# Will this change to a Trainium2 kernel pass its check?

The kernel runs 3 model parts in a row (aimv2, helium, llama1b) on the 8 cores of one Trainium2 chip. It is written with Tile and Bass and kept as a source tree under src/, which a build step joins into one file. The check builds it, runs it in the instruction-level simulator with the race detector on, and compares the outputs with a reference. The source before the change passes.

## The change

~~~diff
--- a/src/aimv2/attend.py
+++ b/src/aimv2/attend.py
@@ -1,3 +1,4 @@
+from src.aimv2 import config
 from src.common import consts, evac, pe, softmax
 def scores(nc, A, L, R, i):
     for part in (("a_kT", 0), ("a_kT", 1), ("a_qT", i // 2)):
@@ -30,6 +31,7 @@
     out = A.f32(bank)[:, (i % 2) * 128:(i % 2) * 128 + 128]
     return L.pe.up(pe.group(nc, out, ((A["a_v"][:, j, :], A["a_pT"][:, j, tok]) for j in range(4))))
 def hand_over(nc, A, L, R, h, bank, at):
-    out = A["a_mixT"][:, :].rearrange("p (s i t) -> p i s t", s=8, i=4)[:, 2 * h:2 * h + 2, :, :]
-    evac.leave(nc, A, L, R, "dve", bank, at, out, A.f32(bank)[:, 0:256].rearrange("p (i s t) -> p i s t", i=2, s=8))
+    for c in range(2):
+        out = A["a_mixT"][:, :].rearrange("p (s j t) -> p j s t", s=8, j=4)[:, config.BLOCKS.index(2 * h + c), :, :]
+        evac.leave(nc, A, L, R, "dve", bank, at, out, A.f32(bank)[:, c * 128:c * 128 + 128].rearrange("p (s t) -> p s t", s=8))
 
--- a/src/aimv2/close.py
+++ b/src/aimv2/close.py
@@ -17,9 +17,9 @@
     n = output.factor(nc, A, L, R, A[f"a_sq{h}"], A[f"a_rs{h}"][:, :], at, 1024, config.NEXT_EPS)
     L.act.hold(nc.vector, n)
     L.dve.hold(nc.vector, L.dve.n)
-    t, w = 16 - 16 * h, 16 + 16 * h
-    L.dve.up(nc.vector.tensor_tensor(out=A[f"a_u{h}"][:, :, :], in0=A[f"a_y{h}"][:, :, t:t + w],
-                                     in1=A[f"a_rs{h}"][:, t:t + w].unsqueeze(1).to_broadcast((128, 8, w)), op=ALU.mult))
+    w = 32 - 16 * h
+    L.dve.up(nc.vector.tensor_tensor(out=A[f"a_u{h}"][:, :, :], in0=A[f"a_y{h}"][:, :, 0:w],
+                                     in1=A[f"a_rs{h}"][:, 0:w].unsqueeze(1).to_broadcast((128, 8, w)), op=ALU.mult))
     L.dve.last(A[f"a_u{h}"])
 def rows(nc, A, L, R, h):
     n = {}
--- a/src/aimv2/config.py
+++ b/src/aimv2/config.py
@@ -2,6 +2,7 @@
 EPS = 1e-5
 NEXT_EPS = 1e-6
 SCALE = 0.088388348
+BLOCKS = (1, 2, 3, 0)
 F_CHUNKS = ((0, 128), (128, 128), (256, 96))
 TENSORS = [
     ("a_x", (128, 4, 1024), BF), ("a_xr", (64, 1024), BF), ("a_g2", (128, 2, 8), BF), ("a_g", (128, 2, 8), F32),
@@ -19,7 +20,7 @@
         (f"a_hm{_h}", (128, 8, 32), BF), (f"a_hmT{_h}", (128, 8, 8, 32), BF),
         (f"a_sil{_h}", (128, 3, 256), BF), (f"a_hid{_h}", (128, 3, 256), BF),
         (f"a_y{_h}", (128, 8, 32), BF), (f"a_sq{_h}", (128, 8, 32), BF), (f"a_rs{_h}", (128, 32), F32),
-        (f"a_u{_h}", (128, 8, 16 + 16 * _h), BF), (f"a_uT{_h}", (128, 8, 8, 16 + 16 * _h), BF), (f"a_rows{_h}", (32, 2, 1024), BF),
+        (f"a_u{_h}", (128, 8, 32 - 16 * _h), BF), (f"a_uT{_h}", (128, 8, 8, 32 - 16 * _h), BF), (f"a_rows{_h}", (32, 2, 1024), BF),
     ]
     for _p in range(2):
         TENSORS += [(f"a_yp{_h}{_p}", (128, 8, 4, 32), BF), (f"a_rp{_h}{_p}", (128, 8, 4, 32), BF)]
--- a/src/aimv2/loads.py
+++ b/src/aimv2/loads.py
@@ -1,4 +1,5 @@
 from concourse import bass
+from src.aimv2 import config
 from src.common import consts
 def interleaved(w):
     return w[:, :].rearrange("(p k) m -> p k m", k=8)
@@ -16,8 +17,8 @@
            part=A["a_wo"][:, 4 * g:4 * g + 4, :], key=("a_wo", g))
 def second(nc, A, W, ins, pid):
     x = ins["aimv2_x"]
-    for i in range(4):
-        W.load("a_xr", x[bass.ds(pid * 16 + 128 * i, 16), :], part=A["a_xr"][i * 16:(i + 1) * 16, :], key=("a_xr", i))
+    for j, block in enumerate(config.BLOCKS):
+        W.load("a_xr", x[bass.ds(pid * 16 + 128 * block, 16), :], part=A["a_xr"][j * 16:(j + 1) * 16, :], key=("a_xr", j))
 def third(nc, A, W, ins, table):
     W.load("a_wg", interleaved(ins["aimv2_w_gate"]))
     W.load("a_wu", interleaved(ins["aimv2_w_up"]))
--- a/src/aimv2/stages.py
+++ b/src/aimv2/stages.py
@@ -99,15 +99,12 @@
     with K.section(f"aimv2_rows{h}") as (nc, A, L, W, R):
         closing.rows(nc, A, L, R, h)
         L.ends(A, pe=f"a_y{h} consts")
-    if h == 0:
-        K.X.move(K.A["h_x20"][:, 0, :], K.A["a_rows0"][16:32, :, :].rearrange("t c n -> t (c n)"), rearrange="R t (S n) -> S (R t) n",
-                 sizes=dict(S=8))
-    else:
-        K.X.move(K.A["h_x21"][:, :, :], K.A["a_rows1"][:, :, :].rearrange("t c n -> t (c n)"),
-                 rearrange="R (i t) (S n) -> S (R t) i n", sizes=dict(i=2, t=16, S=8))
+    blocks = 2 - h
+    K.X.move(K.A[f"h_x2{h}"][:, :, :], K.A[f"a_rows{h}"][0:16 * blocks, :, :].rearrange("t c n -> t (c n)"),
+             rearrange="R (i t) (S n) -> S (R t) i n", sizes=dict(i=blocks, t=16, S=8))
 def result(K, h):
-    y0, rows = K.A["a_y0A"], K.A[f"a_rows{h}"]
+    y0, rows, blocks = K.A["a_y0A"], K.A[f"a_rows{h}"], config.BLOCKS[2 * h:2 * h + 2]
     def pairs(r):
-        return [(y0[16 * r:16 * r + 16, 2 * h + i, :], rows[16 * i:16 * i + 16, 0, :]) for i in range(2)]
-    K.X.to_first(y0[:, 2 * h:2 * h + 2, :], pairs)
+        return [(y0[16 * r:16 * r + 16, block, :], rows[16 * j:16 * j + 16, 0, :]) for j, block in enumerate(blocks)]
+    K.X.to_first([y0[:, block, :] for block in blocks], pairs)
 
--- a/src/common/exchange.py
+++ b/src/common/exchange.py
@@ -34,7 +34,7 @@
                 self.handle.remote_dma(dst, src, remote_sem=arrived, local_sem=read, pid=to.peer_pid,
                                        routing_id=to.peer_routing_id, dma_engine_mask=to.peer_dma_mask)
             if rank == 0:
-                self.handle.wait_inc(arrived, total, acquire=[out])
+                self.handle.wait_inc(arrived, total, acquire=out)
         sent.append(pairs)
     def close(self):
         self.settle("last")
--- a/src/helium/config.py
+++ b/src/helium/config.py
@@ -6,7 +6,7 @@
     ("h_fq", (128, 8, 256), BF), ("h_fk", (128, 8, 128), BF), ("h_fv", (128, 8, 128), BF),
     ("h_cs", (128, 2, 3, 64), BF), ("h_cs2", (128, 2, 3, 64, 2), BF), ("h_csT", (128, 2, 384), BF),
     ("h_qb", (128, 4, 384), BF), ("h_t2", (128, 3, 384), BF), ("h_qr", (128, 3, 384), BF),
-    ("h_v", (128, 3, 128), BF), ("h_x20", (128, 1, 256), BF), ("h_x21", (128, 2, 256), BF),
+    ("h_v", (128, 3, 128), BF), ("h_x20", (128, 2, 256), BF), ("h_x21", (128, 1, 256), BF),
     ("h_scout", (128, 2, 16), BF), ("h_scoutA", (128, 8, 2, 16), BF), ("h_x3", (128, 2, 16), BF), ("h_x3A", (128, 8, 2, 16), BF),
 ]
 for _i in range(3):
--- a/src/helium/output.py
+++ b/src/helium/output.py
@@ -11,11 +11,11 @@
     L.dve.last(A["h_x3"])
     L.pe.last(A["h_wo"], A["h_scoutA"], A["h_x20"], A["consts"])
 def block(nc, A, L, R, i):
-    bank, x2 = R.take(nc.tensor), A["h_x21" if i else "h_x20"]
+    bank, x2 = R.take(nc.tensor), A[f"h_x2{i // 2}"]
     out = A.f32(bank)[:, 0:256]
     n = L.pe.up(pe.group(nc, out, ((A[f"h_mixA{i}"][:, j // 2, j % 2, :], A["h_wo"][:, j, :]) for j in range(16))))
     L.pe.hold(nc.vector, n)
-    L.dve.up(nc.vector.tensor_tensor(out=A[f"h_y1{i}"][:, :], in0=out, in1=x2[:, max(i - 1, 0), :], op=ALU.add))
+    L.dve.up(nc.vector.tensor_tensor(out=A[f"h_y1{i}"][:, :], in0=out, in1=x2[:, i % 2, :], op=ALU.add))
     R.free(bank, L.dve)
     L.dve.last(A[f"h_y1{i}"], x2)
     L.pe.last(A["h_wo"], A[f"h_mixA{i}"])
--- a/src/helium/qkv.py
+++ b/src/helium/qkv.py
@@ -1,20 +1,14 @@
 from src.common import consts, evac, pe
 HEADS = (("h_fk", 0), ("h_fq", 0), ("h_fq", 128), ("h_fv", 0))
-def pair(nc, A, L, R, part, first, on):
-    w, u = 128 * (1 + part), A[f"a_uT{part}"]
+def pair(nc, A, L, R, i, first, on):
+    u, t, tok = A[f"a_uT{i // 2}"], 16 * (i % 2), slice(i * 128, (i + 1) * 128)
     bank = R.take(nc.tensor)
+    psum = A.f32(bank)[:, 0:256].rearrange("p (c t) -> p c t", c=2)
     for c in range(2):
         name, at = HEADS[first + c]
-        out = A.f32(bank)[:, c * w:(c + 1) * w].rearrange("p (r t) -> p r t", r=8)
-        last = pe.group(nc, out, ((A[name][:, k, at:at + 128], u[:, :, k, :]) for k in range(8)))
-    n = L.pe.up(last)
-    for c in range(2):
-        dst = A["h_qb"][:, first + c, 128 * part:128 * part + w]
-        src = A.f32(bank)[:, c * w:(c + 1) * w]
-        evac.leave(nc, A, L, R, on, bank, n, dst.rearrange("p (i r t) -> p r i t", r=8, t=16),
-                   src.rearrange("p (r i t) -> p r i t", r=8, t=16))
-def values(nc, A, L, R, part):
-    blocks = (0,) if part == 0 else (1, 2)
-    evac.turned(nc, A, L, R, "act", [A["h_qb"][:, 3, i * 128:(i + 1) * 128] for i in blocks], consts.get(A, "ident"),
-                128, 128, A["h_v"][:, blocks[0]:blocks[-1] + 1, :], "p (i e) -> p i e", e=128)
+        last = pe.group(nc, psum[:, c, :].rearrange("p (r t) -> p r t", r=8),
+                        ((A[name][:, k, at:at + 128], u[:, :, k, t:t + 16]) for k in range(8)))
+    evac.leave(nc, A, L, R, on, bank, L.pe.up(last), A["h_qb"][:, first:first + 2, tok], psum)
+def values(nc, A, L, R, i):
+    evac.turned(nc, A, L, R, "act", [A["h_qb"][:, 3, i * 128:(i + 1) * 128]], consts.get(A, "ident"), 128, 128, A["h_v"][:, i, :])
 
--- a/src/helium/rope.py
+++ b/src/helium/rope.py
@@ -1,22 +1,17 @@
 from concourse import mybir
 from src.common import consts
 ALU = mybir.AluOpType
-def turn(nc, A, L, R, part):
-    w = 128 * (1 + part)
-    tok = slice(128 * part, 128 * part + w)
+def turn(nc, A, L, R, i):
+    tok = slice(i * 128, (i + 1) * 128)
     qb, t2, qr = (A[n][:, 0:3, tok] for n in ("h_qb", "h_t2", "h_qr"))
-    cos, sin = A["h_csT"][:, 0, tok], A["h_csT"][:, 1, tok]
-    groups = ((0, 3),) if part == 0 else ((0, 2), (2, 3))
-    banks = []
-    for a, b in groups:
-        bank = R.take(nc.tensor)
-        out = A.f32(bank)[:, 0:(b - a) * w].rearrange("p (h t) -> p h t", h=b - a)
-        banks.append((a, b, out, bank, L.pe.up(nc.tensor.matmul(out, consts.get(A, "swap"), qb[:, a:b, :], start=True, stop=True))))
-    L.dve.up(nc.vector.tensor_tensor(out=qr, in0=qb, in1=cos.unsqueeze(1).to_broadcast((128, 3, w)), op=ALU.mult))
-    for a, b, out, bank, n in banks:
-        L.pe.hold(nc.vector, n)
-        n = L.dve.up(nc.vector.tensor_tensor(out=t2[:, a:b, :], in0=out, in1=sin.unsqueeze(1).to_broadcast((128, b - a, w)), op=ALU.mult))
-        R.free(bank, L.dve)
+    cos, sin = (A["h_csT"][:, c, tok].unsqueeze(1).to_broadcast((128, 3, 128)) for c in range(2))
+    bank = R.take(nc.tensor)
+    psum = A.f32(bank)[:, 0:384].rearrange("p (h t) -> p h t", h=3)
+    n = L.pe.up(nc.tensor.matmul(psum, consts.get(A, "swap"), qb, start=True, stop=True))
+    L.dve.up(nc.vector.tensor_tensor(out=qr, in0=qb, in1=cos, op=ALU.mult))
+    L.pe.hold(nc.vector, n)
+    n = L.dve.up(nc.vector.tensor_tensor(out=t2, in0=psum, in1=sin, op=ALU.mult))
+    R.free(bank, L.dve)
     L.dve.hold(nc.vector, n)
     L.dve.up(nc.vector.tensor_tensor(out=qr, in0=qr, in1=t2, op=ALU.add))
 
--- a/src/helium/stages.py
+++ b/src/helium/stages.py
@@ -1,15 +1,15 @@
 from src.helium import attend as attention
 from src.helium import output as projection
 from src.helium import qkv, rope
-def project(K, p):
-    with K.section(f"helium_qkv{p}") as (nc, A, L, W, R):
+def project(K, i):
+    with K.section(f"helium_qkv{i}") as (nc, A, L, W, R):
         for first in (0, 2):
-            qkv.pair(nc, A, L, R, p, first, "dve" if first else "act")
-        L.ends(A, pe=f"a_uT{p} h_fq h_fk h_fv", act="h_qb", dve="h_qb")
-def turn(K, p):
-    with K.section(f"helium_rope{p}") as (nc, A, L, W, R):
-        rope.turn(nc, A, L, R, p)
-        qkv.values(nc, A, L, R, p)
+            qkv.pair(nc, A, L, R, i, first, "dve" if first else "act")
+        L.ends(A, pe=f"a_uT{i // 2} h_fq h_fk h_fv", act="h_qb", dve="h_qb")
+def turn(K, i):
+    with K.section(f"helium_rope{i}") as (nc, A, L, W, R):
+        rope.turn(nc, A, L, R, i)
+        qkv.values(nc, A, L, R, i)
         L.ends(A, pe="h_qb consts", act="h_v", dve="h_qb h_t2 h_qr h_csT")
 def scores(K, i):
     with K.section(f"helium_scores{i}") as (nc, A, L, W, R):
@@ -29,8 +29,6 @@
         L.ends(A, pe=f"h_v h_pT{i}")
     if i == 0:
         K.X.move(K.A["h_scoutA"][:, :, :, :], K.A["h_scout"][:, :, :], repeat="R p h t -> S p R h t")
-    else:
-        send(K, i)
 def send(K, i):
     K.X.move(K.A[f"h_mixA{i}"][:, :, :, :], K.A[f"h_mix{i}"][:, :, :], repeat="R p h t -> S p R h t")
 def scout(K):
@@ -41,5 +39,5 @@
     with K.section(f"helium_output{i}") as (nc, A, L, W, R):
         projection.block(nc, A, L, R, i)
     y1 = K.A[f"h_y1A{i}"]
-    K.X.to_first(y1[:, :, :], lambda r: [(y1[:, r, :], K.A[f"h_y1{i}"][:, :])])
+    K.X.to_first([y1[:, :, :]], lambda r: [(y1[:, r, :], K.A[f"h_y1{i}"][:, :])])
 
--- a/src/llama1b/stages.py
+++ b/src/llama1b/stages.py
@@ -51,7 +51,7 @@
 def output(K):
     with K.section("llama1b_output") as (nc, A, L, W, R):
         projection.parts(nc, A, L, R)
-    K.X.to_first(K.A["l_rp"][:, :], lambda r: [(K.A["l_rp"][16 * r:16 * r + 16, :], K.A["l_yp"][:, :])])
+    K.X.to_first([K.A["l_rp"][:, :]], lambda r: [(K.A["l_rp"][16 * r:16 * r + 16, :], K.A["l_yp"][:, :])])
 def total(K):
     with K.section("llama1b_total") as (nc, A, L, W, R):
         projection.total(nc, A, L, R, projection.residual(nc, A, L, R))
--- a/src/schedule.py
+++ b/src/schedule.py
@@ -28,43 +28,46 @@
         helium.turn_weights(K, 0)
         helium.mix(K, 0)
         aimv2.close(K)
+        helium.project(K, 1)
+        helium.turn(K, 1)
         aimv2.rows(K, 1)
+        helium.scores(K, 1)
+        helium.divide(K, 1)
+        helium.turn_weights(K, 1)
+        helium.mix(K, 1)
         llama.pairs(K, "K")
         helium.scout(K)
         helium.send(K, 0)
+        helium.send(K, 1)
         aimv2.result(K, 0)
         aimv2.result(K, 1)
         llama.keys(K, range(8))
         K.warm(3)
-        helium.project(K, 1)
+        helium.project(K, 2)
         K.warm(3)
         llama.merge(K)
         llama.gain(K)
-        helium.turn(K, 1)
+        helium.turn(K, 2)
         K.warm(4)
         llama.project(K)
-        K.warm(2)
+        helium.output(K, 0)
         llama.place(K)
-        for i in (1, 2):
-            helium.scores(K, i)
+        helium.scores(K, 2)
         llama.scores(K)
-        helium.divide(K, 1)
-        helium.turn_weights(K, 1)
+        helium.divide(K, 2)
+        helium.turn_weights(K, 2)
         llama.exponents(K)
-        helium.divide(K, 2)
         llama.pairs(K, "V", (0,))
+        helium.mix(K, 2)
+        helium.send(K, 2)
         llama.divide(K)
-        helium.mix(K, 1)
-        helium.turn_weights(K, 2)
         llama.turn_weights(K)
         llama.pairs(K, "V", (1,))
-        helium.mix(K, 2)
         llama.mix(K)
-        helium.output(K, 0)
+        helium.output(K, 1)
         store(K, outs[0][:, :].rearrange("(i p) n -> p i n", p=128), K.A["a_y0A"][:, :, :])
         store_block(K, outs, 0)
         llama.output(K)
-        helium.output(K, 1)
         helium.output(K, 2)
         store_block(K, outs, 1)
         llama.total(K)
~~~

## Review

The diff resizes a_u0, a_u1, a_uT0, a_uT1, h_x20 and h_x21, and reorders the blocks in a_mixT, a_xr and a_rows. Which lines of src/ name these tiles or set where they lie, so that shared memory and lifetimes can be followed from there?

~~~text
$ grep -rnE 'a_uT?[0-9{]|h_x2[01{]|a_mixT|a_xr|a_rows|TENSORS|layout' src
src/aimv2/stages.py:22:    K.X.move(K.A["a_mixS"][:, :, :], K.A["a_mixT"][:, :], "mix", rearrange="R e (S t) -> S e R t", sizes=dict(R=8, S=8, t=64))
src/aimv2/stages.py:45:        L.ends(A, pe="a_wo a_mixS a_sq ones consts", act="a_xrT a_x1 a_sq a_rs eps", dve="a_xrT a_x1 a_xg a_g a_rs")
src/aimv2/stages.py:83:    K.X.move(K.A["a_uT0"][:, :, :, :], K.A["a_u0"][:, :, :], repeat="R p k t -> S p R k t")
src/aimv2/stages.py:96:    K.X.move(K.A["a_uT1"][:, :, :, :], K.A["a_u1"][:, :, :], repeat="R p k t -> S p R k t")
src/aimv2/stages.py:103:        K.X.move(K.A["h_x20"][:, 0, :], K.A["a_rows0"][16:32, :, :].rearrange("t c n -> t (c n)"), rearrange="R t (S n) -> S (R t) n",
src/aimv2/stages.py:106:        K.X.move(K.A["h_x21"][:, :, :], K.A["a_rows1"][:, :, :].rearrange("t c n -> t (c n)"),
src/aimv2/stages.py:109:    y0, rows = K.A["a_y0A"], K.A[f"a_rows{h}"]
src/aimv2/config.py:6:TENSORS = [
src/aimv2/config.py:7:    ("a_x", (128, 4, 1024), BF), ("a_xr", (64, 1024), BF), ("a_g2", (128, 2, 8), BF), ("a_g", (128, 2, 8), F32),
src/aimv2/config.py:13:    ("a_mixT", (128, 512), BF), ("a_mixS", (128, 8, 64), BF),
src/aimv2/config.py:14:    ("a_xrT", (128, 8, 64), BF), ("a_x1", (128, 8, 64), F32), ("a_sq", (128, 8, 64), BF), ("a_xg", (128, 8, 64), F32),
src/aimv2/config.py:18:    TENSORS += [
src/aimv2/config.py:22:        (f"a_u{_h}", (128, 8, 16 + 16 * _h), BF), (f"a_uT{_h}", (128, 8, 8, 16 + 16 * _h), BF), (f"a_rows{_h}", (32, 2, 1024), BF),
src/aimv2/config.py:25:        TENSORS += [(f"a_yp{_h}{_p}", (128, 8, 4, 32), BF), (f"a_rp{_h}{_p}", (128, 8, 4, 32), BF)]
src/aimv2/config.py:26:TENSORS += [("a_y0A", (128, 4, 1024), BF)]
src/aimv2/config.py:27:RECEIVED = ("a_mixS", "a_hmT0", "a_hmT1", "a_rp00", "a_rp01", "a_rp10", "a_rp11", "a_uT0", "a_uT1", "a_y0A")
src/aimv2/output.py:7:    W.hold(nc.tensor, *(("a_xr", i) for i in range(4)))
src/aimv2/output.py:8:    _, n = evac.turned(nc, A, L, R, "act", [A["a_xr"][:, k::8] for k in range(8)], consts.get(A, "ident", 64)[:, 0:64],
src/aimv2/output.py:9:                       128, 64, A["a_xrT"][:, :, :], "p (k t) -> p k t", k=8)
src/aimv2/output.py:10:    L.pe.last(A["a_xr"])
src/aimv2/output.py:21:    n = L.dve.up(nc.vector.tensor_tensor(out=x1, in0=out.rearrange("p (k t) -> p k t", k=4), in1=A["a_xrT"][:, ks, :], op=ALU.add))
src/aimv2/close.py:21:    L.dve.up(nc.vector.tensor_tensor(out=A[f"a_u{h}"][:, :, :], in0=A[f"a_y{h}"][:, :, t:t + w],
src/aimv2/close.py:23:    L.dve.last(A[f"a_u{h}"])
src/aimv2/close.py:33:        evac.leave(nc, A, L, R, "dve" if c else "act", bank, at, A[f"a_rows{h}"][:, 0, c * 512:(c + 1) * 512], A.f32(bank)[0:32, :])
src/aimv2/close.py:36:    L.dve.up(nc.vector.tensor_copy(out=A[f"a_rows{h}"][:, 1, :], in_=A[f"a_rows{h}"][:, 0, :]))
src/aimv2/close.py:37:    L.ends(A, act=f"a_rows{h}", dve=f"a_rows{h}")
src/aimv2/front.py:50:    L.dve.last(A["a_mixT"])
src/aimv2/loads.py:20:        W.load("a_xr", x[bass.ds(pid * 16 + 128 * i, 16), :], part=A["a_xr"][i * 16:(i + 1) * 16, :], key=("a_xr", i))
src/aimv2/attend.py:33:    out = A["a_mixT"][:, :].rearrange("p (s i t) -> p i s t", s=8, i=4)[:, 2 * h:2 * h + 2, :, :]
src/schedule.py:9:    K = kit.Kit(tc, ins, (consts.TENSORS, a_config.TENSORS, h_config.TENSORS, l_config.TENSORS),
src/common/arena.py:1:from src.common import layout
src/common/arena.py:20:        for generations in layout.REGIONS:
src/common/consts.py:11:TENSORS = [("consts", (128, TOTAL), BF), ("ones", (128, 128), BF), ("zeros", (128, 128), BF), ("eps", (128, 2), F32)]
src/common/layout.py:2:    (("a_x", "a_hs", "a_hT", "a_wq", "a_wk", "a_wv", "a_qT", "a_kT", "a_v", "a_mixT"),
src/common/layout.py:4:    (("a_p",), ("a_yp00", "a_yp01"), ("a_rows0",)),
src/common/layout.py:5:    (("a_pT",), ("a_yp10", "a_yp11"), ("a_rows1",)),
src/llama1b/config.py:5:TENSORS = [
src/helium/stages.py:8:        L.ends(A, pe=f"a_uT{p} h_fq h_fk h_fv", act="h_qb", dve="h_qb")
src/helium/config.py:3:TENSORS = [
src/helium/config.py:9:    ("h_v", (128, 3, 128), BF), ("h_x20", (128, 1, 256), BF), ("h_x21", (128, 2, 256), BF),
(46 lines in all)
~~~

The grep shows a_rows0 and a_rows1 in src/common/layout.py lines 4 and 5, a_mixT in line 2, and the arena that uses the layout. From there: which tiles share regions there, generation by generation?

~~~text
$ cat -n src/common/layout.py | sed -n '1,40p'
1	REGIONS = (
2	    (("a_x", "a_hs", "a_hT", "a_wq", "a_wk", "a_wv", "a_qT", "a_kT", "a_v", "a_mixT"),
3	     ("a_sil0", "a_sil1", "a_hid0", "a_hid1", "l_K2", "l_V", "l_w")),
4	    (("a_p",), ("a_yp00", "a_yp01"), ("a_rows0",)),
5	    (("a_pT",), ("a_yp10", "a_yp11"), ("a_rows1",)),
6	    (("a_wo",), ("l_KT", "l_wo")),
7	    (("h_wq", "h_wk", "h_wv"),
8	     ("h_qb", "h_t2", "h_qr", "h_p0", "h_p1", "h_p2", "l_wk", "l_pT", "l_dg", "l_vx", "l_M", "l_kn", "l_a", "l_b")),
9	    (("l_K",), ("h_pT1", "h_pT2", "l_p")),
10	    (("a_wg", "a_wu", "a_wd"), ("l_V20", "l_V21", "l_yp", "l_qk", "l_v"), ("l_y2",)),
11	)
~~~

Line 9 lays h_pT1, h_pT2 and l_p over l_K, and line 8 lays h_qb, h_p1 and l_wk over h_wq, h_wk and h_wv; the diff moves helium block 1 ahead of the llama pairs. From lines 7 to 9: does the arena make a later generation wait, and on what?

~~~text
$ cat -n src/common/arena.py | sed -n '1,80p'
1	from src.common import layout
2	from src.common.dtypes import BF, F32
3	BASE = 16512
4	def width(shape, dtype):
5	    n = 2 if dtype == BF else 4
6	    for s in shape[1:]:
7	        n *= s
8	    return (n + 31) // 32 * 32
9	class Arena:
10	    def __init__(self, nc):
11	        self.nc, self.end, self.t, self.ready = nc, BASE, {}, {}
12	        self.banks = [nc.alloc_psum_tensor(f"bank{i}", (128, 512), F32) for i in range(8)]
13	    def place(self, name, shape, dtype=BF):
14	        t = self.nc.alloc_sbuf_tensor_at(name, tuple(shape), dtype, offset=self.end)
15	        self.end += width(shape, dtype)
16	        self.t[name] = t
17	        return t
18	    def plan(self, *tables):
19	        todo = {name: (shape, dtype) for table in tables for name, shape, dtype in table}
20	        for generations in layout.REGIONS:
21	            start = top = self.end
22	            for names in generations:
23	                self.end = start
24	                for name in names:
25	                    self.place(name, *todo.pop(name))
26	                top = max(top, self.end)
27	            self.end = top
28	        for name, (shape, dtype) in todo.items():
29	            self.place(name, shape, dtype)
30	    def __getitem__(self, name):
31	        return self.t[name]
32	    def f32(self, b):
33	        return self.banks[b][:, :]
34	    def bf16(self, b):
35	        return self.banks[b][:, :].bitcast(BF)
~~~

The diff moves calls in src/schedule.py; its hunk does not show what stands before helium.turn_weights block 0 or the loads. In which order do the sections and the l_K consumers stand in the source before the change?

~~~text
$ cat -n src/schedule.py | sed -n '1,80p'
1	from src.aimv2 import config as a_config
2	from src.aimv2 import stages as aimv2
3	from src.common import consts, kit
4	from src.helium import config as h_config
5	from src.helium import stages as helium
6	from src.llama1b import config as l_config
7	from src.llama1b import stages as llama
8	def run(tc, ins, outs):
9	    K = kit.Kit(tc, ins, (consts.TENSORS, a_config.TENSORS, h_config.TENSORS, l_config.TENSORS),
10	                a_config.RECEIVED + h_config.RECEIVED + l_config.RECEIVED)
11	    with K.exchanges():
12	        aimv2.attention(K)
13	        llama.constants(K)
14	        aimv2.output(K)
15	        aimv2.first_up(K)
16	        aimv2.down(K, 0, 0)
17	        aimv2.down(K, 0, 1)
18	        aimv2.second_up(K)
19	        aimv2.last_loads(K)
20	        aimv2.down(K, 1, 0)
21	        aimv2.down(K, 1, 1)
22	        K.warm(12)
23	        helium.project(K, 0)
24	        helium.turn(K, 0)
25	        helium.scores(K, 0)
26	        helium.divide(K, 0)
27	        aimv2.rows(K, 0)
28	        helium.turn_weights(K, 0)
29	        helium.mix(K, 0)
30	        aimv2.close(K)
31	        aimv2.rows(K, 1)
32	        llama.pairs(K, "K")
33	        helium.scout(K)
34	        helium.send(K, 0)
35	        aimv2.result(K, 0)
36	        aimv2.result(K, 1)
37	        llama.keys(K, range(8))
38	        K.warm(3)
39	        helium.project(K, 1)
40	        K.warm(3)
41	        llama.merge(K)
42	        llama.gain(K)
43	        helium.turn(K, 1)
44	        K.warm(4)
45	        llama.project(K)
46	        K.warm(2)
47	        llama.place(K)
48	        for i in (1, 2):
49	            helium.scores(K, i)
50	        llama.scores(K)
51	        helium.divide(K, 1)
52	        helium.turn_weights(K, 1)
53	        llama.exponents(K)
54	        helium.divide(K, 2)
55	        llama.pairs(K, "V", (0,))
56	        llama.divide(K)
57	        helium.mix(K, 1)
58	        helium.turn_weights(K, 2)
59	        llama.turn_weights(K)
60	        llama.pairs(K, "V", (1,))
61	        helium.mix(K, 2)
62	        llama.mix(K)
63	        helium.output(K, 0)
64	        store(K, outs[0][:, :].rearrange("(i p) n -> p i n", p=128), K.A["a_y0A"][:, :, :])
65	        store_block(K, outs, 0)
66	        llama.output(K)
67	        helium.output(K, 1)
68	        helium.output(K, 2)
69	        store_block(K, outs, 1)
70	        llama.total(K)
71	        store_block(K, outs, 2)
72	        store(K, outs[2][:, :], K.A["l_y2"][:, :])
73	def store(K, out, src):
74	    with K.tc.If(K.pid == 0):
75	        K.nc.sync.dma_start(out=out, in_=src)
76	def store_block(K, outs, i):
77	    store(K, outs[1][i * 128:(i + 1) * 128, :], K.A[f"h_y1A{i}"][:, :, :].rearrange("p r n -> p (r n)"))
~~~

The arena orders nothing: it restarts each generation at the same offset, so h_pT1 begins at the first byte of l_K, and the change would place turn_weights of block 1 ahead of llama.pairs. Which lines load, read or release l_K, l_K2 and l_V, and which write or release h_pT1 and its neighbours?

~~~text
$ grep -rnE 'l_K|l_V"|l_V2|l_\{|h_pT|h_p\{|\("l_p"|"l_p |def pairs|def keys|frees|ends\(self|W\.load\(f?"l_|def section' src
src/aimv2/stages.py:110:    def pairs(r):
src/common/kit.py:23:    def section(self, name):
src/common/lanes.py:22:    def ends(self, A, **names):
src/common/lanes.py:27:    def section(self, name):
src/common/layout.py:3:     ("a_sil0", "a_sil1", "a_hid0", "a_hid1", "l_K2", "l_V", "l_w")),
src/common/layout.py:6:    (("a_wo",), ("l_KT", "l_wo")),
src/common/layout.py:9:    (("l_K",), ("h_pT1", "h_pT2", "l_p")),
src/common/layout.py:10:    (("a_wg", "a_wu", "a_wd"), ("l_V20", "l_V21", "l_yp", "l_qk", "l_v"), ("l_y2",)),
src/llama1b/stages.py:10:def pairs(K, which, halves=(0, 1)):
src/llama1b/stages.py:14:def keys(K, which):
src/llama1b/mix.py:5:    L.ends(A, pe="l_p consts", act="l_pT")
src/llama1b/mix.py:12:        values = A[f"l_V2{a // 4}"][:, a % 4, :, :, :]
src/llama1b/mix.py:24:    L.ends(A, pe="l_V20 l_V21 l_pT l_vx l_dg", act="l_M", dve="l_M")
src/llama1b/config.py:8:    ("l_K", (128, 16, 4, 64), BF), ("l_V", (128, 16, 4, 64), BF), ("l_K2", (128, 8, 4, 2, 64), BF), ("l_V20", (128, 4, 4, 2, 64), BF),
src/llama1b/config.py:9:    ("l_V21", (128, 4, 4, 2, 64), BF),
src/llama1b/config.py:10:    ("l_KT", (128, 8, 512), BF), ("l_h", (128, 16, 16), BF), ("l_sq", (128, 16, 16), F32), ("l_s16", (128, 16), F32),
src/llama1b/config.py:13:    ("l_vx", (64, 2, 64), BF), ("l_stat", (64, 8), F32), ("l_p", (64, 512), BF), ("l_pT", (128, 4, 64), BF),
src/llama1b/cache.py:17:def pairs(nc, A, L, W, which, c):
src/llama1b/cache.py:19:    out = A["l_K2"][:, 4 * c:4 * c + 4, :, :, :] if which == "K" else A[f"l_V2{c}"][:, :, :, :, :]
src/llama1b/cache.py:22:    L.dve.last(A["l_" + which], A["l_K2" if which == "K" else f"l_V2{c}"])
src/llama1b/cache.py:24:    evac.turned(nc, A, L, R, "act", [A["l_K2"][:, a, j, :, :].rearrange("p two e -> p (two e)") for j in range(4)],
src/llama1b/cache.py:25:                consts.get(A, "ident"), 128, 128, A["l_KT"][:, a, :])
src/llama1b/cache.py:26:    L.ends(A, pe="l_K2 consts", act="l_KT")
src/llama1b/scores.py:10:    L.pe.up(pe.group(nc, A.f32(old)[0:64, :], ((q[a], A["l_KT"][:, a, :]) for a in range(8))))
src/llama1b/scores.py:11:    L.pe.last(A["l_Q"], A["l_kn"], A["l_KT"], A.banks[new], A.banks[old])
src/llama1b/scores.py:25:    L.ends(A, act="l_p l_stat", dve="l_stat")
src/llama1b/loads.py:2:    W.load("l_g", ins["llama1b_g_a"][:].rearrange("(r q n) -> q r n", r=8, n=2), part=A["l_g"][:, :].rearrange("q (r n) -> q r n", n=2))
src/llama1b/loads.py:4:        W.load("l_cs", ins[name][0:1, :].to_broadcast((16, 32)), part=A["l_cs"][:, c, :], key=("l_cs", c))
src/llama1b/loads.py:9:        W.load("l_" + which, src[:, part, :, :], part=A["l_" + which][:, part, :, :], key=("l_" + which, c))
src/llama1b/loads.py:13:            W.load("l_w", ins["llama1b_w_q"][:, :].rearrange("(r q n) m -> q n r m", r=8, n=2)[:, n, 4 * c:4 * c + 4, :],
src/llama1b/loads.py:16:    W.load("l_w" + which, ins["llama1b_w_" + which][:, :].rearrange("(r q n) m -> q r (n m)", r=8, n=2),
src/llama1b/loads.py:22:        W.load("l_wo", w[:, :, cols], part=A["l_wo"][:, :, cols], key=("l_wo", c))
src/helium/stages.py:17:        L.ends(A, pe="h_qr consts", act=f"h_p{i} h_stat{i}", dve=f"h_stat{i}")
src/helium/stages.py:21:        L.ends(A, dve=f"h_p{i} h_stat{i}")
src/helium/stages.py:25:        L.ends(A, pe=f"h_p{i} consts", act=f"h_pT{i}", dve=f"h_pT{i}" if i == 2 else "")
src/helium/stages.py:29:        L.ends(A, pe=f"h_v h_pT{i}")
src/helium/config.py:14:    TENSORS += [(f"h_stat{_i}", (128, 3, 2), F32), (f"h_p{_i}", (128, 2, _n), BF), (f"h_pT{_i}", (128, _i + 1, 2, 128), BF),
src/helium/loads.py:12:def keys(name):
src/helium/attend.py:18:        softmax.exponents(nc, L, s, A[f"h_p{i}"][:, h, :], st[:, 0, h:h + 1], st[:, 1, h:h + 1], m)
src/helium/attend.py:24:        softmax.weigh(nc, L, A[f"h_p{i}"][:, h, :], st[:, 2, h:h + 1])
(43 lines in all)
~~~

The grep shows src/llama1b/cache.py line 19 choosing l_K2 as the output and line 22 naming l_K as last read on DVE, while src/helium/stages.py line 25 ends h_pT1 on ACT. From src/llama1b/cache.py: on which engine is l_K read, over which bytes, and behind which wait?

~~~text
$ cat -n src/llama1b/cache.py | sed -n '1,30p'
1	from src.common import consts, evac
2	def constants(nc, A, L):
3	    L.pool.up(nc.gpsimd.memset(A["l_Q"][:, :], 0.0))
4	    L.pool.up(nc.gpsimd.memset(A["l_ones"][:, :], 1.0))
5	    L.pool.last(A["l_Q"], A["l_ones"])
6	def angles(nc, A, L, W):
7	    W.hold(nc.gpsimd, ("l_cs", 0), ("l_cs", 1))
8	    for c in range(2):
9	        L.pool.up(nc.gpsimd.tensor_copy(out=A["l_cos"][:, c, :], in_=A["l_cs"][:, 0, :]))
10	        L.pool.up(nc.gpsimd.tensor_scalar_mul(A["l_sin"][:, c, :], A["l_cs"][:, 1, :], 1.0 if c else -1.0))
11	    L.pool.last(A["l_cs"], A["l_cos"], A["l_sin"])
12	def merge(nc, A, L, W, which):
13	    W.hold(nc.vector, "l_w" + which)
14	    at = 256 if which == "k" else 320
15	    L.dve.up(nc.vector.tensor_copy(out=A["l_w"][:, :, at:at + 64], in_=A["l_w" + which][:, :, :]))
16	    L.dve.last(A["l_w"], A["l_w" + which])
17	def pairs(nc, A, L, W, which, c):
18	    W.hold(nc.vector, ("l_" + which, 2 * c), ("l_" + which, 2 * c + 1))
19	    out = A["l_K2"][:, 4 * c:4 * c + 4, :, :, :] if which == "K" else A[f"l_V2{c}"][:, :, :, :, :]
20	    src = A["l_" + which][:, 8 * c:8 * c + 8, :, :].rearrange("p (a two) j e -> p a two j e", two=2)
21	    L.dve.up(nc.vector.tensor_copy(out=out.rearrange("p a j two e -> p a two j e"), in_=src))
22	    L.dve.last(A["l_" + which], A["l_K2" if which == "K" else f"l_V2{c}"])
23	def turn(nc, A, L, R, a):
24	    evac.turned(nc, A, L, R, "act", [A["l_K2"][:, a, j, :, :].rearrange("p two e -> p (two e)") for j in range(4)],
25	                consts.get(A, "ident"), 128, 128, A["l_KT"][:, a, :])
26	    L.ends(A, pe="l_K2 consts", act="l_KT")
~~~

The section method sits in src/common/kit.py line 23 and every section is opened through it. What does a section open there?

~~~text
$ cat -n src/common/kit.py | sed -n '1,80p'
1	from contextlib import contextmanager
2	from concourse.mybir import EngineType as E
3	from src.common import arena, consts, exchange, lanes, pe, ring, stream
4	class Kit:
5	    def __init__(self, tc, ins, tables, received):
6	        self.tc, self.nc, self.ins, self.received = tc, tc.nc, ins, received
7	        self.A = arena.Arena(self.nc)
8	        self.A.plan(*tables)
9	        self.table = self.nc.inline_tensor(consts.table(), "consts")
10	        self.L = lanes.Lanes(tc, 12)
11	        self.W, self.R = stream.Stream(self.nc, self.A, self.L), ring.Ring(self.A, range(7))
12	        self.X, self.pid, self.held = None, None, None
13	    @contextmanager
14	    def exchanges(self):
15	        ordered = {E.PE, E.DVE, E.Pool, E.SP}
16	        self.nc.gpsimd.memset(self.A["l_rp"][:, :], 0.0)
17	        with self.tc.manual_schedule(engines=ordered), exchange.opened(self.tc, [self.A[n][:] for n in self.received], 28) as self.X:
18	            yield
19	    def warm(self, count):
20	        with self.section("warm") as (nc, A, L, W, R):
21	            pe.warm(nc, A, L, count)
22	    @contextmanager
23	    def section(self, name):
24	        with self.L.section(name):
25	            self.W.open()
26	            self.R.open()
27	            self.A.ready.clear()
28	            yield self.nc, self.A, self.L, self.W, self.R
~~~

The move calls for h_x20 and a_mixT stand in src/aimv2/stages.py; the attention order in the diff changes block placement. In src/aimv2/stages.py, which loads are issued, and in which sections?

~~~text
$ cat -n src/aimv2/stages.py | sed -n '1,80p'
1	from src.aimv2 import close as closing
2	from src.aimv2 import config, front, loads
3	from src.aimv2 import mlp as hidden
4	from src.aimv2 import output as projection
5	from src.common import norms, pe
6	from src.helium import angles, fold
7	from src.helium import loads as h_loads
8	from src.llama1b import loads as l_loads
9	def attention(K):
10	    with K.section("aimv2_attention") as (nc, A, L, W, R):
11	        nc.scalar.preload_act_table_set(norms.TABLES)
12	        loads.first(nc, A, W, K.ins, K.table)
13	        norms.constants(nc, A, L)
14	        loads.output(nc, A, W, K.ins, 0)
15	        K.pid = nc.sync.partition_id()
16	        loads.second(nc, A, W, K.ins, K.pid)
17	        loads.output(nc, A, W, K.ins, 1)
18	        loads.third(nc, A, W, K.ins, K.table)
19	        h_loads.small(nc, A, W, K.ins)
20	        l_loads.small(nc, A, W, K.ins)
21	        front.run(nc, A, L, W, R)
22	    K.X.move(K.A["a_mixS"][:, :, :], K.A["a_mixT"][:, :], "mix", rearrange="R e (S t) -> S e R t", sizes=dict(R=8, S=8, t=64))
23	def output(K):
24	    with K.section("helium_twice") as (nc, A, L, W, R):
25	        angles.twice(nc, A, L, W)
26	    with K.section("quiet_loads") as (nc, A, L, W, R):
27	        W.depth = 3
28	        for name in ("q", "k"):
29	            h_loads.raw(nc, A, W, K.ins, name)
30	        W.depth = 2
31	        loads.fourth(nc, A, W, K.ins)
32	        h_loads.raw(nc, A, W, K.ins, "v")
33	        h_loads.output(nc, A, W, K.ins)
34	        l_loads.cache(nc, A, W, K.ins, "K")
35	    K.warm(12)
36	    with K.section("aimv2_output") as (nc, A, L, W, R):
37	        n = projection.residual(nc, A, L, W, R)
38	        for g in range(2):
39	            s = projection.project(nc, A, L, R, g, n)
40	        pe.warm(nc, A, L, 2)
41	        n = projection.factor(nc, A, L, R, A["a_sq"], A["a_rs"][:, :], s, 1024, config.EPS)
42	        for h in range(2):
43	            projection.spread(nc, A, L, h, n)
44	        nc.scalar.preload_act_table_set("silu_and_others")
45	        L.ends(A, pe="a_wo a_mixS a_sq ones consts", act="a_xrT a_x1 a_sq a_rs eps", dve="a_xrT a_x1 a_xg a_g a_rs")
46	    for h in range(2):
47	        K.X.move(K.A[f"a_hmT{h}"][:, :, :, :], K.A[f"a_hm{h}"][:, :, :], repeat="R p k t -> S p R k t")
48	    with K.section("helium_fold_q") as (nc, A, L, W, R):
49	        fold.gains(nc, A, L, W)
50	        fold.chunks(nc, A, L, W, "q", range(8))
51	        L.ends(A, dve="h_g2 h_g")
52	        angles.turn(nc, A, L, R)
53	        pe.warm(nc, A, L, 28)
54	def send(K, h, p):
55	    K.X.move(K.A[f"a_rp{h}{p}"][:, :, :, :], K.A[f"a_yp{h}{p}"][:, :, :, :].rearrange("p s k t -> p (s k t)"), f"parts{h}",
56	             rearrange="R p (S k t) -> S p R k t", sizes=dict(R=8, S=8, k=4, t=32))
57	def down(K, h, p):
58	    with K.section(f"aimv2_down{h}{p}") as (nc, A, L, W, R):
59	        hidden.down(nc, A, L, R, h, p, 0)
60	        if h == 0:
61	            fold.chunks(nc, A, L, W, "v", (2 * p, 2 * p + 1))
62	        L.ends(A, pe=f"a_wd a_hid{h}")
63	    send(K, h, p)
64	def first_up(K):
65	    with K.section("aimv2_up0") as (nc, A, L, W, R):
66	        for n, (h, m) in enumerate(((0, 0), (0, 1), (0, 2), (1, 0))):
67	            hidden.up(nc, A, L, R, h, m)
68	            fold.chunks(nc, A, L, W, "k", (2 * n, 2 * n + 1))
69	        L.ends(A, pe="a_wg a_wu a_hmT0 a_hmT1", act="a_sil0 a_sil1", dve="a_sil1 a_hid1")
70	def second_up(K):
71	    with K.section("aimv2_up1") as (nc, A, L, W, R):
72	        for m in (1, 2):
73	            hidden.up(nc, A, L, R, 1, m)
74	            fold.chunks(nc, A, L, W, "v", (2 * m + 2, 2 * m + 3))
75	        nc.scalar.preload_act_table_set(norms.TABLES)
76	        pe.warm(nc, A, L, 6)
77	        for p in range(2):
78	            s = closing.reduce(nc, A, L, R, 0, p)
79	        pe.warm(nc, A, L, 2)
80	        closing.norm(nc, A, L, R, 0, s)
~~~

src/llama1b/cache.py lines 18 to 21 copy l_K on nc.vector after a W.hold on the keys of its loads; kit.py opens the lanes section, the stream and the ring, and clears A.ready; aimv2/stages.py line 34 issues the l_K load in quiet_loads before warm. Hazards open: h_pT1 against l_K, h_x2 sizes, wait_inc acquiring two slices, exchange order. In src/common/lanes.py: what do last, ends, hold and section order between sections and shared bytes?

~~~text
$ cat -n src/common/lanes.py | sed -n '1,80p'
1	from contextlib import contextmanager
2	class Lane:
3	    def __init__(self, home, name):
4	        self.home, self.sem, self.n, self.seen = home, home.tc.alloc_semaphore(name), 0, {}
5	    def up(self, ins, by=1):
6	        ins.then_inc(self.sem, by)
7	        self.n += by
8	        return self.n
9	    def hold(self, engine, n):
10	        if n > self.seen.get(engine.engine, 0):
11	            engine.wait_ge(self.sem, n)
12	            self.seen[engine.engine] = n
13	    def last(self, *tensors):
14	        self.home.done.setdefault((self.sem, self.n), []).extend(t[:] for t in tensors)
15	class Lanes:
16	    def __init__(self, tc, loads):
17	        self.tc, self.done = tc, None
18	        self.pe, self.act, self.dve, self.pool = (Lane(self, n) for n in ("pe", "act", "dve", "pool"))
19	        self.loads = [Lane(self, f"load{i}") for i in range(loads)]
20	    def engine(self, nc, on):
21	        return (nc.vector, self.dve) if on == "dve" else (nc.scalar, self.act)
22	    def ends(self, A, **names):
23	        for lane, text in names.items():
24	            if text:
25	                getattr(self, lane).last(*(A[name] for name in text.split()))
26	    @contextmanager
27	    def section(self, name):
28	        lanes = [self.pe, self.act, self.dve, self.pool, *self.loads]
29	        for lane in lanes:
30	            lane.n, lane.seen = 0, {}
31	        self.done = {}
32	        with self.tc.tile_critical(name=name, done=self.done):
33	            yield
34	            for lane in lanes:
35	                if lane.n:
36	                    self.done.setdefault((lane.sem, lane.n), [])
37	        self.done = None
~~~

Lane counts restart in each section, done maps semaphore counts to tiles, and tile_critical gets it; src/common/lanes.py shows no check of shared bytes itself. l_K (128,16,4,64) is 16 x 4 x 64 x 2 = 8192 bytes per partition, and its first bytes are those of h_pT1. What in the library notices a read of a tensor whose bytes another tensor wrote?

~~~text
$ grep -rnE 'another tensor|stale|overwritten|overwrote|clobber|uninit|overlap|last writer|last_writer|owner' lib/concourse
(library or docs, not printed)
~~~

The hits shown did not say what notices a read of overlaid bytes. The docs may state it: what orders sections whose tensors from alloc_sbuf_tensor_at share bytes, and does the simulator flag a later read through the older tensor?

~~~text
$ grep -rnE 'alloc_sbuf_tensor_at|tile_critical|same bytes|other tensor|another tensor|stale|uninitiali[sz]ed|raw tensor|shadow memory|NaN' docs
(library or docs, not printed)
~~~

docs/trainium-docs/programming-models/02-tile.md line 154 shows, for sections with done=, that tensors which alloc_sbuf_tensor_at puts on the same bytes under differing names count as aliases, and that Tile, outside a section's body and at its edges, keeps their accesses in order as it would overlapping ones to a single tensor, even where the bytes differ; no line shown there says whether a later read through the older alias is flagged. Which messages in the library tell a read of unwritten or foreign bytes from a merely wrong value?

~~~text
$ grep -rnE '[Rr]ead.*(unwritten|never written|[Uu]ninitiali[sz]ed|not written|no longer|other tensor|different tensor|another (tensor|alias))|(alias|foreign).*(wrote|written|read of|reads)|(written|wrote) (by|through) (another|a different|the other)' lib/concourse
(library or docs, not printed)
~~~

lib/concourse/bass_interp_rust.pyi line 462 answers: a read of unwritten bytes, or of another tensor's bytes, raises by default. In traced order the l_K load, the new h_pT1 write, then the cache.py line 21 copy of l_K follow each other. Open because unread: the body of llama.pairs, the acquire list in exchange.py and the exchange order. Does the check stop at that copy with this kind of failure?

## Verdict

1. The change makes the first 32 AIMv2 rows of each core hold blocks 1 and 2, and traces Helium scores, divide, turn_weights and mix of block 1 before llama.pairs(K, "K"); before, turn_weights(1) stood after it (src/schedule.py lines 32 and 52).
2. src/common/layout.py line 9 gives (l_K) and (h_pT1, h_pT2, l_p) one region. src/common/arena.py lines 22 to 25 restart each generation at the same offset, so h_pT1 begins on the first byte of l_K. h_pT1 takes 2 x 2 x 128 x 2 = 1024 bytes per partition of the 16 x 4 x 64 x 2 = 8192 of l_K.
3. src/aimv2/stages.py line 34 issues the l_K load long before. Before the change the DVE copy in src/llama1b/cache.py lines 20 and 21 had read l_K before h_pT1 was written. Its slice for c = 0 starts at row 0, so it covers those 1024 bytes.
4. Now h_pT1 is written between load and copy. With done=, outside the section bodies and at their edges, Tile orders accesses to tensors that alloc_sbuf_tensor_at put on shared bytes under different names (docs/trainium-docs/programming-models/02-tile.md line 154), so likely no race and no cycle: the order kept is likely the wrong one.
5. By default the simulator raises on a read of bytes that another tensor last wrote (lib/concourse/bass_interp_rust.pyi line 462), which ranks above wrong values.
6. Still open, weighed lower: the body of llama.pairs, the acquire list in src/common/exchange.py, the exchange order, and the resized h_x20 and h_x21. The risk that weighs most is step 4, and it fires as a bad read.

Forecast: bad read.

## The check

~~~text
tile_stack_aimv2_helium_llama1b.py: 43 modules, 1361 lines
E   concourse.bass_interp.WorkerFailure: Worker process crashed during simulation: 2 (exit code 1), 3 (exit code 1), 4 (exit code 1), 5 (exit code 1), 6 (exit code 1), 7 (exit code 1)
E   Worker 2 raised RuntimeError: Attempt to read data for sbuf tensor timed_kernel/l_K_139 (id: 51) accessed memory that's potentially conflicting with
E     - timed_kernel/h_pT1_140 (debug: Some(OpDebugInfo(OpDebugInfoData { op_name: None, tensorizer_id: None, filename: Some("tile_stack_aimv2_helium_llama1b.py"), lineno: Some(679), bass_funcname: Some("common_arena__Arena.place"), kernel_name: Some("test_tile_stack_aimv2_helium_llama1b:timed_kernel"), 
E    [len(self.mem_ids) = 143]
E   caused by RuntimeError: in instruction I-1641: OpDebugInfo(OpDebugInfoData { op_name: None, tensorizer_id: None, filename: Some("tile_stack_aimv2_helium_llama1b.py"), lineno: Some(1045), bass_funcname: Some("llama1b_cache__pairs"), kernel_name: Some("test_tile_stack_aimv2_helium_llama1b:timed_kernel"), 
E   (The other workers' errors are in this exception's `raised`, and on stderr.)
1 failed
~~~

## Finding the cause

The check stops in llama1b_cache__pairs on l_K against h_pT1, as the layout and order foretold. Moving llama.pairs(K, "K") ahead of helium.turn_weights(K, 1) in src/schedule.py would restore the order. What else does llama.pairs in src/llama1b/stages.py do, such as loads or engine waits, that could tie it to its place?

~~~text
$ cat -n src/llama1b/stages.py | sed -n '1,60p'
1	from src.llama1b import cache, loads
2	from src.llama1b import mix as mixing
3	from src.llama1b import output as projection
4	from src.llama1b import project as projections
5	from src.llama1b import rope
6	from src.llama1b import scores as scoring
7	def constants(K):
8	    with K.section("llama1b_constants") as (nc, A, L, W, R):
9	        cache.constants(nc, A, L)
10	def pairs(K, which, halves=(0, 1)):
11	    with K.section("llama1b_pairs") as (nc, A, L, W, R):
12	        for c in halves:
13	            cache.pairs(nc, A, L, W, which, c)
14	def keys(K, which):
15	    with K.section("llama1b_keys") as (nc, A, L, W, R):
16	        for a in which:
17	            cache.turn(nc, A, L, R, a)
18	def merge(K):
19	    with K.section("llama1b_merge") as (nc, A, L, W, R):
20	        cache.angles(nc, A, L, W)
21	        for which in ("k", "v"):
22	            cache.merge(nc, A, L, W, which)
23	def gain(K):
24	    with K.section("llama1b_gain") as (nc, A, L, W, R):
25	        projections.gain(nc, A, L)
26	        L.dve.hold(nc.sync, 1)
27	        W.depth = 12
28	        loads.cache(nc, A, W, K.ins, "V")
29	        loads.output(nc, A, W, K.ins)
30	def project(K):
31	    with K.section("llama1b_project") as (nc, A, L, W, R):
32	        rope.turn(nc, A, L, R, *projections.run(nc, A, L, R))
33	def place(K):
34	    with K.section("llama1b_place") as (nc, A, L, W, R):
35	        rope.place(nc, A, L, R)
36	def scores(K):
37	    with K.section("llama1b_scores") as (nc, A, L, W, R):
38	        K.held = scoring.run(nc, A, L, R)
39	def exponents(K):
40	    with K.section("llama1b_exponents") as (nc, A, L, W, R):
41	        scoring.exponents(nc, A, L, R, *K.held)
42	def divide(K):
43	    with K.section("llama1b_divide") as (nc, A, L, W, R):
44	        scoring.divide(nc, A, L)
45	def turn_weights(K):
46	    with K.section("llama1b_turn") as (nc, A, L, W, R):
47	        mixing.turn(nc, A, L, R)
48	def mix(K):
49	    with K.section("llama1b_mix") as (nc, A, L, W, R):
50	        mixing.run(nc, A, L, R)
51	def output(K):
52	    with K.section("llama1b_output") as (nc, A, L, W, R):
53	        projection.parts(nc, A, L, R)
54	    K.X.to_first([K.A["l_rp"][:, :]], lambda r: [(K.A["l_rp"][16 * r:16 * r + 16, :], K.A["l_yp"][:, :])])
55	def total(K):
56	    with K.section("llama1b_total") as (nc, A, L, W, R):
57	        projection.total(nc, A, L, R, projection.residual(nc, A, L, R))
~~~

llama.pairs calls cache.pairs for each half in a section and nothing else, so nothing in src/llama1b/stages.py lines 10 to 13 ties it to its place. Line 25 of src/helium/stages.py ended h_pT1 in turn_weights. In src/helium, which function writes h_pT1, so that the copy need stand ahead of that one alone?

~~~text
$ grep -rnE 'h_pT|turn_weights|def |attention\.' src/helium
src/helium/stages.py:4:def project(K, i):
src/helium/stages.py:9:def turn(K, i):
src/helium/stages.py:14:def scores(K, i):
src/helium/stages.py:16:        attention.exponents(nc, A, L, R, i, attention.scores(nc, A, L, R, i))
src/helium/stages.py:18:def divide(K, i):
src/helium/stages.py:20:        attention.divide(nc, A, L, i)
src/helium/stages.py:22:def turn_weights(K, i):
src/helium/stages.py:24:        attention.turn(nc, A, L, R, i)
src/helium/stages.py:25:        L.ends(A, pe=f"h_p{i} consts", act=f"h_pT{i}", dve=f"h_pT{i}" if i == 2 else "")
src/helium/stages.py:26:def mix(K, i):
src/helium/stages.py:28:        attention.mix(nc, A, L, R, i, i == 0)
src/helium/stages.py:29:        L.ends(A, pe=f"h_v h_pT{i}")
src/helium/stages.py:32:def send(K, i):
src/helium/stages.py:34:def scout(K):
src/helium/stages.py:38:def output(K, i):
src/helium/angles.py:2:def twice(nc, A, L, W):
src/helium/angles.py:6:def turn(nc, A, L, R):
src/helium/config.py:14:    TENSORS += [(f"h_stat{_i}", (128, 3, 2), F32), (f"h_p{_i}", (128, 2, _n), BF), (f"h_pT{_i}", (128, _i + 1, 2, 128), BF),
src/helium/output.py:4:def scout(nc, A, L, R):
src/helium/output.py:13:def block(nc, A, L, R, i):
src/helium/rope.py:4:def turn(nc, A, L, R, i):
src/helium/fold.py:5:def gains(nc, A, L, W):
src/helium/fold.py:10:def chunks(nc, A, L, W, name, ks):
src/helium/loads.py:1:def small(nc, A, W, ins):
src/helium/loads.py:5:def raw(nc, A, W, ins, name):
src/helium/loads.py:12:def keys(name):
src/helium/loads.py:14:def output(nc, A, W, ins):
src/helium/attend.py:2:def scores(nc, A, L, R, i):
src/helium/attend.py:11:def exponents(nc, A, L, R, i, banks):
src/helium/attend.py:20:def divide(nc, A, L, i):
src/helium/attend.py:25:def turn(nc, A, L, R, i):
src/helium/attend.py:26:    m, out = 2 * (i + 1), A[f"h_pT{i}"][:, :, :, :].rearrange("p j h t -> p (j h t)")
src/helium/attend.py:31:def mix(nc, A, L, R, i, scout):
src/helium/attend.py:34:    n = L.pe.up(pe.group(nc, out, ((A["h_v"][:, j, :], A[f"h_pT{i}"][:, j, :, :]) for j in range(i + 1))))
src/helium/qkv.py:3:def pair(nc, A, L, R, i, first, on):
src/helium/qkv.py:12:def values(nc, A, L, R, i):
~~~

src/helium/attend.py lines 26 and 34 show that the turn function names h_pT1 as its output and mix reads it; no writer in scores or divide appears in that list. This patch traces the l_K copy just before helium.turn_weights(K, 1). Does the check then pass, or does another fault lie behind this one?

The message names a read of l_K that meets bytes last written through h_pT1, in llama1b_cache__pairs. src/common/layout.py line 9 gives h_pT1 the bytes of l_K from the first byte on, since src/common/arena.py restarts each generation at the same offset. l_K is loaded once, in aimv2.output. The change traces helium.turn_weights(K, 1) in src/schedule.py after aimv2.rows(K, 1) and ahead of llama.pairs(K, "K"); before, it stood after. So src/helium/attend.py turn writes h_pT1 over the loaded cache rows, and the DVE copy in src/llama1b/cache.py line 21 reads them afterwards. The moved line in src/schedule.py sets it off. Tracing the copy ahead of turn_weights brings back the earlier order of the two.

~~~diff
--- a/src/schedule.py
+++ b/src/schedule.py
@@ -33,9 +33,9 @@
         aimv2.rows(K, 1)
         helium.scores(K, 1)
         helium.divide(K, 1)
+        llama.pairs(K, "K")
         helium.turn_weights(K, 1)
         helium.mix(K, 1)
-        llama.pairs(K, "K")
         helium.scout(K)
         helium.send(K, 0)
         helium.send(K, 1)
~~~

The l_K read comes before the h_pT1 write again, so the bad read should go away. The check likely passes, since l_K2 lies in another region whose first generation is done; the exchange order and the wait_inc acquire list remain unread and could still fail.

~~~text
tile_stack_aimv2_helium_llama1b.py: 43 modules, 1361 lines
Relative error of output 0 in the simulator: 3.955e-03
Relative error of output 1 in the simulator: 6.542e-03
Relative error of output 2 in the simulator: 7.873e-03
1 passed
~~~

The fix was run again with one part left out at a time (lines of the changed kernel):
- src/schedule.py:36: needed; without it: E   concourse.bass_interp.WorkerFailure: Worker process crashed during simulation: 1 (exit code 1), 2 (exit code 1), 3 (exit code 1), 4 (exit code 1), 5 (exit code 1), 6 (exit code 1), 7 (exit code 1)
- src/schedule.py:38: needed; without it: E   concourse.bass_interp.WorkerFailure: Worker process crashed during simulation: 1 (exit code 1), 2 (exit code 1), 3 (exit code 1), 4 (exit code 1), 5 (exit code 1), 6 (exit code 1), 7 (exit code 1)

## Why

In src/common/layout.py line 9, h_pT1 comes first in a later generation of the region that begins with l_K, and src/common/arena.py starts each generation of a region at the same offset, so h_pT1 lies on the first bytes of l_K. The change traced helium.turn_weights(K, 1) ahead of llama.pairs(K, "K") in src/schedule.py. h_pT1 was thus written over the loaded l_K before the DVE copy in src/llama1b/cache.py line 21 read it. The check stopped in llama1b_cache__pairs, naming l_K and h_pT1. Tracing llama.pairs(K, "K") just before helium.turn_weights(K, 1), with nothing else in the changed kernel altered, made the check pass.

To carry away: the kernel held with the l_K copy traced before the h_pT1 write on shared bytes, and failed with the two reversed.

Read before the verdict: src/common/layout.py:1-40, src/common/arena.py:1-80, src/schedule.py:1-80, src/llama1b/cache.py:1-30, src/common/kit.py:1-80, src/aimv2/stages.py:1-80, src/common/lanes.py:1-80.
